# Will this change to a Trainium2 kernel pass its check?

The kernel runs 3 model parts in a row (fastc, vitl, phimoe) on the 8 cores of one Trainium2 chip. It is written with Tile and Bass and kept as a source tree under src/, which a build step joins into one file. The check builds it, runs it in the instruction-level simulator with the race detector on, and compares the outputs with a reference. The source before the change passes.

## The change

~~~diff
--- a/src/fastc/final.py
+++ b/src/fastc/final.py
@@ -6,10 +6,9 @@
 from src.vitl.config import EPS as NEXT_EPS
 from src.vitl.config import FIRST
 from src.vitl.config import OWN as NEXT_OWN
-def out(m, f, g, tick):
+def out(m, f, g, root):
     nc, dve = m.nc, m.dve
-    f.norm.part(m, g, 0, f.x[:, g, :], tick)
-    dve.wait(f.norm.measure(m, g, EPS))
+    dve.wait(root)
     mean, root = f.norm.rows_of(g)
     dve.wait(dve.did(nc.vector.scalar_tensor_tensor(f.x[:, g, :], f.x[:, g, :], mean, f.bc["g_out"][:, :], ALU.subtract, ALU.mult)))
     made = dve.did(nc.vector.scalar_tensor_tensor(f.y0[g][:, :], f.x[:, g, :], root, f.bc["b_out"][:, :], ALU.mult, ALU.add))
@@ -17,9 +16,11 @@
     return f.norm.measure(m, g, NEXT_EPS)
 def then_out(m, f):
     def tail(done, joins, between):
-        root = out(m, f, 0, joins[0]())
-        joins[1]()
+        f.norm.part(m, 0, 0, f.x[:, 0, :], joins[0]())
+        root, joined = out(m, f, 0, f.norm.measure(m, 0, EPS)), joins[1]()
         done.at(f.norm.apply(m, 0, f.y0[0][:, :], NEXT_EPS, root), f.norm.xn[0], f.y0[0], *f.bc.values())
+        f.norm.part(m, 1, 0, f.x[:, 1, :], joined)
+        f.norm.measure(m, 1, EPS)
     return tail
 def turn_out(m, f, g):
     with section(m, "turn_out") as done:
--- a/src/phimoe/leave.py
+++ b/src/phimoe/leave.py
@@ -8,7 +8,7 @@
         own.begin(done)
         for j in range(2):
             nc.tensor.matmul(ps[:, 128 * j : 128 * j + 128], lhsT=h.res[:, j, :], rhs=m.const.ident[:, :], start=j == 0, stop=False)
-        own.down(20)
+        own.down(28)
         by_half = h.mix_all[:, :, :].rearrange("p (v a) (h b) -> p a v h b", a=2, b=OWN)
         for a, (line, copy) in enumerate(((m.dve, nc.vector.tensor_copy), (act, nc.scalar.copy))):
             out = h.mixT[:, :, :].rearrange("p (v h) (a b) -> p a v h b", v=4, a=2)[:, a]
@@ -22,7 +22,7 @@
         act.did(nc.scalar.copy(out=h.y2[:, :], in_=ps))
         done.at(ready, h.res, h.mixT, h.wo, m.const.ident, m.arena.pairs[3])
         done.act = [h.y2, m.arena.pairs[3]]
-        own.down(12)
+        own.down(4)
         own.end()
 def mix_to_all(h):
     return to_all(h.mix_all[:, :, :], h.mix[:, :], "R p f -> S p R f")
--- a/src/phimoe/prepare.py
+++ b/src/phimoe/prepare.py
@@ -21,17 +21,18 @@
         pe.wait(self.tiles)
         dve.wait(pe.did(nc.tensor.matmul(ps, lhsT=h.tiles16[:, :, :].rearrange("b h c -> b (h c)"), rhs=m.const.ident[0:OWN, 0:OWN], start=True, stop=True)))
         dve.did(nc.vector.tensor_scalar(h.mask[:, :], ps, 1.0, 1e30, ALU.subtract, ALU.mult))
-def turn_keys(m, h):
+def turn_keys(m, h, blocks):
     nc, pe, act = m.nc, m.pe, m.act
     with section(m, "ph_keys") as done:
-        for j, b in enumerate((0, 1, 4, 5)):
+        for j in blocks:
+            b = j % 2
             ps = m.arena.bank16(b)
             for n in range(8):
                 t = nc.tensor.transpose(ps[:, n * 128 : n * 128 + 128], h.keys[:, 4 * j + n // 2, n % 2, :], m.const.ident[:, :])
             act.wait(pe.did(t))
             t = act.did(nc.scalar.copy(out=h.keys[:, 4 * j : 4 * j + 4, :, :].rearrange("p b t k -> p (b t k)"), in_=ps))
-            done.at(t, h.keys, m.arena.pairs[b // 2])
-        done.pe = [h.keys, m.const.ident, m.arena.pairs[0], m.arena.pairs[2]]
+            done.at(t, h.keys, m.arena.pairs[0])
+        done.pe = [h.keys, m.const.ident, m.arena.pairs[0]]
 def prepare(m, h):
     with section(m, "ph_prepare") as done:
         Constants(m, h).mask(m, h)
--- a/src/schedule.py
+++ b/src/schedule.py
@@ -46,7 +46,7 @@
         cc.send(to_next(f, v, 0))
         second_group(m, f)
         fold_bias_now(m, v)
-        turn_keys(m, h)
+        turn_keys(m, h, (0, 1))
         turn_out(m, f, 1)
         cc.send(to_next(f, v, 1))
 def vitl(m, f, v, h, stream, y0_all):
@@ -63,6 +63,7 @@
         cc.send(vl_attend.to_owners(v))
     store_rows(m, f, y0_all)
     prepare(m, h)
+    turn_keys(m, h, (2, 3))
     stream.start(16, behind=(v.mix_got,))
     own = Own(m, v)
     with opened(m, [h.last_got[:, :, :]], 1, "last") as cc:
--- a/src/vitl/enter.py
+++ b/src/vitl/enter.py
@@ -32,9 +32,10 @@
     if part:
         emit([m.arena.bank(4)[:, 0:64], m.arena.bank(5)[:, 0:64]], 1, 1, 16, as_comes(0, 64, 1), as_comes(2 * MANY, 64, 1))
 def values(m, v, ready, plan):
-    nc, pe = m.nc, m.pe
+    nc, pe, free = m.nc, m.pe, {}
     pe.wait(ready)
     for tiles, b, line in plan:
+        pe.wait(free.get(b))
         for n, t in enumerate(tiles):
             ps = m.arena.bank(b)[:, 128 * n : 128 * n + 128]
             add_row(m, ps, v.bv2[:, :], 0, 128)
@@ -43,7 +44,7 @@
         line.wait(pe.did(last))
         src = m.arena.bank(b)[:, 0 : 128 * len(tiles)].rearrange("p (a c) -> p a c", c=64)
         out = v.V[:, tiles[0] : tiles[-1] + 1, :, :].rearrange("p t h c -> p (t h) c")[:, :, 0:64]
-        line.did(nc.scalar.copy(out=out, in_=src) if line is m.act else nc.vector.tensor_copy(out=out, in_=src))
+        free[b] = line.did(nc.scalar.copy(out=out, in_=src) if line is m.act else nc.vector.tensor_copy(out=out, in_=src))
 def enter(m, v):
     nc, pe, act, dve = m.nc, m.pe, m.act, m.dve
     with section(m, "vl_enter_0") as done:
@@ -59,9 +60,12 @@
     with section(m, "vl_enter_1") as done:
         ready = collect(m, v, 1)
         queries_keys(m, v, 1)
-        values(m, v, ready, (((3, 4), 6, dve), ((5, 6), 7, act), ((7,), 0, dve)))
-        done.pe = [v.c_all[1], v.c, v.folded, v.bv2, m.const.pick, *m.arena.pairs]
-        done.act = [v.kT, v.V, v.bias, *m.arena.pairs[1:]]
-        done.dve = [v.qT, v.V, v.bias, m.arena.pairs[0], *m.arena.pairs[2:]]
+        done.at(act.now(), v.kT, v.bias, m.arena.pairs[1], m.arena.pairs[2])
+        done.at(dve.now(), v.qT, v.bias, m.arena.pairs[0], m.arena.pairs[2])
+        values(m, v, ready, (((3, 4), 6, dve), ((5, 6), 7, act), ((7,), 6, dve)))
+        done.at(pe.now(), *m.arena.pairs)
+        done.pe = [v.c_all[1], v.c, v.folded, v.bv2, m.const.pick]
+        done.act = [v.V, m.arena.pairs[3]]
+        done.dve = [v.V, m.arena.pairs[3]]
         done.pool = [v.c_all[1], v.c]
 
--- a/src/vitl/project.py
+++ b/src/vitl/project.py
@@ -21,7 +21,6 @@
         add_row(m, ps, v.b_o[:, cols], 0, 128)
         y0 = slice(cols.start % 512, (cols.stop - 1) % 512 + 1)
         nc.tensor.matmul(ps, lhsT=m.const.ident[:, :], rhs=v.xr[:, y0], start=False, stop=False)
-    keep_warm(m, 2)
     turner.flip(lambda k: v.mix_got[:, k, :], 8)
     mixT = turner.plain(v.mixT[:, :, :], 8)
     for c, (ps, cols) in enumerate(x):
~~~

## Review

src/schedule.py: in what order are turn_keys, prepare, enter, then_out and stream.start called around the changed lines?

~~~text
$ cat -n src/schedule.py | sed -n '1,80p'
1	from src.common.exchange import in_written_order, on_core_0, opened
2	from src.common.names import BF16, SP
3	from src.common.stream import Stream
4	from src.fastc import attend as fc_attend
5	from src.fastc.conv import conv
6	from src.fastc.config import EPS
7	from src.fastc.ffn import ffn, then_norm
8	from src.fastc.final import rows_plan, second_group, store_rows, then_out, to_next, turn_out
9	from src.fastc.qkv import queries_keys, to_heads, values, values_to_heads
10	from src.fastc.start import Meanwhile, load_small, other_diagonals, start
11	from src.fastc.state import Fastc
12	from src.phimoe import attend as ph_attend
13	from src.phimoe.leave import leave, mix_to_all, y2_of_all
14	from src.phimoe.prepare import prepare, turn_keys
15	from src.phimoe.rows import shares_to_all
16	from src.phimoe.state import Phimoe
17	from src.vitl import attend as vl_attend
18	from src.vitl.config import PIECES
19	from src.vitl.enter import enter
20	from src.vitl.fold import Fold, fold_bias_now
21	from src.vitl.last import last_mlp
22	from src.vitl.mlp import Own, rest
23	from src.vitl.project import last_to_all, project, turn_bias
24	from src.vitl.state import Vitl
25	def fastc(m, f, v, h, stream):
26	    start(m, f, stream)
27	    ffn(m, f, f.xin, "f1", f.f1up, f.f1down, Meanwhile(m, f), then_norm(m, f, EPS), 3)
28	    with opened(m, [f.qT[0:64, :], f.kT[0:64, :]], 2) as cc:
29	        queries_keys(m, f)
30	        cc.send(*to_heads(f))
31	    with opened(m, [f.V[:, :, 0:64]], 3, "values") as cc:
32	        values(m, f)
33	        cc.send(*values_to_heads(f))
34	    other_diagonals(m, f)
35	    stream.start(3, 4, 5, 6, behind=(f.kT, f.V))
36	    with opened(m, [f.mix_got[0:84, :, :]], 1) as cc:
37	        fc_attend.attend(m, f)
38	        cc.send(fc_attend.to_owners(f))
39	    stream.start(8, 9, behind=(f.mix_got,))
40	    load_small(m, f, v, h)
41	    with opened(m, [c[:, :, :, :] for c in v.c_all], 2) as cc:
42	        conv(m, f)
43	        stream.start(10, 11)
44	        ffn(m, f, f.x, "f2", f.f2up, f.f2down, Fold(m, v), then_out(m, f), 5)
45	        turn_out(m, f, 0)
46	        cc.send(to_next(f, v, 0))
47	        second_group(m, f)
48	        fold_bias_now(m, v)
49	        turn_keys(m, h)
50	        turn_out(m, f, 1)
51	        cc.send(to_next(f, v, 1))
52	def vitl(m, f, v, h, stream, y0_all):
53	    turn_bias(m, v)
54	    enter(m, v)
55	    stream.start(12, behind=v.c_all)
56	    plan, outs = rows_plan(f, v, y0_all)
57	    with opened(m, outs, 2, "aside") as cc:
58	        cc.point_to_point(m, plan, outs)
59	    stream.start(7, 13, 14)
60	    v.load_late(m)
61	    with opened(m, [v.mix_got[:, :, :]], 1) as cc:
62	        vl_attend.attend(m, v)
63	        cc.send(vl_attend.to_owners(v))
64	    store_rows(m, f, y0_all)
65	    prepare(m, h)
66	    stream.start(16, behind=(v.mix_got,))
67	    own = Own(m, v)
68	    with opened(m, [h.last_got[:, :, :]], 1, "last") as cc:
69	        project(m, v, h)
70	        last_to_all(m, h, cc)
71	    with opened(m, [h.shares[:, :, :]], 1) as cc:
72	        last_mlp(m, v, h, own)
73	        cc.send(shares_to_all(h))
74	    stream.start(17, 15, 18, behind=(h.shares,))
75	    return own
76	def phimoe(m, v, h, own):
77	    store = m.nc.sync.dma_start
78	    rows = m.outs[1][:, :].rearrange("(r p) f -> p r f", p=128)
79	    def y1_out(i):
80	        cols = slice(PIECES[i][0], PIECES[i][0] + PIECES[i][1])
~~~

Lines 44 to 65 of src/schedule.py show the order: ffn with then_out, turn_out 0, second_group, fold_bias_now, turn_keys, turn_out 1, then enter, attend, prepare. src/fastc/final.py: which joins, waits and group numbers stand in out, then_out, turn_out and second_group?

~~~text
$ cat -n src/fastc/final.py | sed -n '1,80p'
1	from src.common.engines import section
2	from src.common.exchange import on_core_0, to_all
3	from src.common.names import ALU, SP
4	from src.common.warm import keep_warm
5	from src.fastc.config import EPS, OWN, OWN_ROWS
6	from src.vitl.config import EPS as NEXT_EPS
7	from src.vitl.config import FIRST
8	from src.vitl.config import OWN as NEXT_OWN
9	def out(m, f, g, tick):
10	    nc, dve = m.nc, m.dve
11	    f.norm.part(m, g, 0, f.x[:, g, :], tick)
12	    dve.wait(f.norm.measure(m, g, EPS))
13	    mean, root = f.norm.rows_of(g)
14	    dve.wait(dve.did(nc.vector.scalar_tensor_tensor(f.x[:, g, :], f.x[:, g, :], mean, f.bc["g_out"][:, :], ALU.subtract, ALU.mult)))
15	    made = dve.did(nc.vector.scalar_tensor_tensor(f.y0[g][:, :], f.x[:, g, :], root, f.bc["b_out"][:, :], ALU.mult, ALU.add))
16	    f.norm.part(m, g, 0, f.y0[g][:, :], made)
17	    return f.norm.measure(m, g, NEXT_EPS)
18	def then_out(m, f):
19	    def tail(done, joins, between):
20	        root = out(m, f, 0, joins[0]())
21	        joins[1]()
22	        done.at(f.norm.apply(m, 0, f.y0[0][:, :], NEXT_EPS, root), f.norm.xn[0], f.y0[0], *f.bc.values())
23	    return tail
24	def turn_out(m, f, g):
25	    with section(m, "turn_out") as done:
26	        keep_warm(m, 4 if g else 1)
27	        ps = m.arena.bank16(6 + g)[:, 0:512].rearrange("p (k t) -> p k t", t=128)
28	        for k in range(4):
29	            t = m.nc.tensor.transpose(ps[:, k, :], f.norm.xn[g][:, k:512:4], m.const.ident[:, :])
30	        m.act.wait(m.pe.did(t))
31	        m.act.did(m.nc.scalar.copy(out=f.cT[g][:, :, :], in_=ps[:, :, OWN_ROWS[g]]))
32	        done.pe = [f.norm.xn[g], m.const.ident, m.const.pick, m.arena.pairs[0], m.arena.pairs[3]]
33	        done.act = [f.cT[g], m.arena.pairs[3]]
34	def second_group(m, f):
35	    with section(m, "second_group") as done:
36	        root = out(m, f, 1, None)
37	        done.at(f.norm.apply(m, 1, f.y0[1][:, :], NEXT_EPS, root), f.norm.xn[1], f.y0[1])
38	        done.dve = [f.x, *f.bc.values(), *f.norm.own()]
39	        done.pool = [f.norm.rstd, f.norm.mv, m.const.half]
40	def to_next(f, v, g):
41	    return to_all(v.c_all[g][:, :, :, :].rearrange("p r k t -> p r (k t)"), f.cT[g][:, :, :].rearrange("p k t -> p (k t)"), "R p f -> S p R f")
42	def rows_plan(f, v, y0_all):
43	    plan = [[] for _ in range(8)]
44	    for r in range(8):
45	        for g, own in enumerate(OWN_ROWS):
46	            first, src = OWN * r + 80 * g, f.y0[g]
47	            if r:
48	                plan[r].append((0, 0, y0_all[first : first + 80, :], src[own.start : own.stop, :]))
49	            t = max(first, FIRST)
50	            while t < first + 80:
51	                c, p = divmod(t - FIRST, NEXT_OWN)
52	                n = min(first + 80 - t, NEXT_OWN - p)
53	                plan[r].append((c, 1, v.xr[p : p + n, :], src[own.start + t - first : own.start + t - first + n, :]))
54	                t += n
55	    return plan, [y0_all[:, :], v.xr[:, :]]
56	def store_rows(m, f, y0_all):
57	    for _ in on_core_0(m, SP):
58	        for g, own in enumerate(OWN_ROWS):
59	            m.nc.sync.dma_start(out=m.outs[0][80 * g : 80 * g + 80, :], in_=f.y0[g][own.start : own.stop, :])
60	        m.nc.sync.dma_start(out=m.outs[0][OWN:, :], in_=y0_all[OWN:, :])
~~~

src/fastc/final.py line 36 calls out for group 1 with None, so the changed out starts with a wait on nothing, while the group 1 measure is made inside then_out. Where is the norm class with part, measure, rows_of, apply and own defined, and who calls them?

~~~text
$ grep -rnE 'def (part|measure|rows_of|apply|own|section|wait|did|at|now|keep_warm|bank|bank16)\(|\.measure\(|rows_of\(|norm\.part|norm\.apply' src
src/vitl/project.py:31:        v.norm.part(m, 0, c, ps, pe.did(last))
src/common/warm.py:8:def keep_warm(m, n, bank=0):
src/common/arena.py:10:    def at(self, name, shape, dtype):
src/common/arena.py:22:    def bank(self, i):
src/common/arena.py:24:    def bank16(self, i):
src/common/engines.py:5:    def did(self, ins):
src/common/engines.py:9:    def wait(self, *ticks):
src/common/engines.py:17:    def now(self):
src/common/engines.py:22:    def at(self, tick, *tensors):
src/common/engines.py:26:def section(m, name):
src/common/norms.py:13:    def part(self, m, g, c, x, ready):
src/common/norms.py:16:    def measure(self, m, g, eps):
src/common/norms.py:22:    def rows_of(self, g):
src/common/norms.py:24:    def apply(self, m, g, x, eps, root=None):
src/common/norms.py:25:        m.dve.wait(root or self.measure(m, g, eps))
src/common/norms.py:26:        return m.dve.did(m.nc.vector.tensor_scalar(self.xn[g][self.p, :], x, *self.rows_of(g), ALU.subtract, ALU.mult))
src/common/norms.py:28:        mean, root = self.rows_of(0)
src/common/norms.py:29:        m.dve.wait(self.measure(m, 0, eps))
src/common/norms.py:42:        root = self.measure(m, 0, eps)
src/common/norms.py:47:    def own(self):
src/fastc/final.py:11:    f.norm.part(m, g, 0, f.x[:, g, :], tick)
src/fastc/final.py:12:    dve.wait(f.norm.measure(m, g, EPS))
src/fastc/final.py:13:    mean, root = f.norm.rows_of(g)
src/fastc/final.py:16:    f.norm.part(m, g, 0, f.y0[g][:, :], made)
src/fastc/final.py:17:    return f.norm.measure(m, g, NEXT_EPS)
src/fastc/final.py:22:        done.at(f.norm.apply(m, 0, f.y0[0][:, :], NEXT_EPS, root), f.norm.xn[0], f.y0[0], *f.bc.values())
src/fastc/final.py:37:        done.at(f.norm.apply(m, 1, f.y0[1][:, :], NEXT_EPS, root), f.norm.xn[1], f.y0[1])
~~~

The list places part, measure, rows_of, apply and own in src/common/norms.py and did, wait, now, at and section in src/common/engines.py. Which tiles, columns and engines do part and measure write for group 0 and group 1?

~~~text
$ cat -n src/common/norms.py | sed -n '1,55p'
1	from src.common.names import ACT, ALU, BF16, F32
2	class Norm:
3	    def __init__(self, m, name, rows, groups, width, first=0):
4	        self.rows, self.groups, self.width, self.p = rows, groups, width, slice(first, first + rows)
5	        self.parts = 1 if width <= 512 else 3
6	        at = m.arena.at
7	        self.stats = at(name + "_stats", [128, groups, self.parts, 6], F32)
8	        self.mv = at(name + "_mv", [128, groups, 2], F32)
9	        self.rstd = at(name + "_rstd", [128, groups], F32)
10	        self.xn = [at(f"{name}_xn{g}", [128, width], BF16) for g in range(groups)]
11	    def clear(self, m):
12	        return m.pool.did(m.nc.gpsimd.memset(self.mv[:, :, :], 1.0))
13	    def part(self, m, g, c, x, ready):
14	        m.dve.wait(ready)
15	        self.last = m.dve.did(m.nc.vector.bn_stats(out=self.stats[self.p, g, c, :], in_=x))
16	    def measure(self, m, g, eps):
17	        nc, dve, pool, p = m.nc, m.dve, m.pool, self.p
18	        dve.wait(self.last)
19	        dve.wait(dve.did(nc.vector.bn_aggr(out=self.mv[p, g, :], in_=self.stats[p, g, :, :])))
20	        pool.wait(dve.did(nc.vector.tensor_scalar(self.mv[p, g, 1:2], self.mv[p, g, 1:2], eps, None, ALU.add)))
21	        return pool.did(nc.gpsimd.tensor_tensor(self.rstd[:, g : g + 1], self.mv[:, g, 1:2], m.const.half[:, 0:1], ALU.pow))
22	    def rows_of(self, g):
23	        return self.mv[self.p, g, 0:1], self.rstd[self.p, g : g + 1]
24	    def apply(self, m, g, x, eps, root=None):
25	        m.dve.wait(root or self.measure(m, g, eps))
26	        return m.dve.did(m.nc.vector.tensor_scalar(self.xn[g][self.p, :], x, *self.rows_of(g), ALU.subtract, ALU.mult))
27	    def by_both(self, m, x, eps, shift):
28	        mean, root = self.rows_of(0)
29	        m.dve.wait(self.measure(m, 0, eps))
30	        m.act.wait(m.dve.did(m.nc.vector.scalar_tensor_tensor(shift[self.p, :], mean, -1.0, root, ALU.mult, ALU.mult)))
31	        for ps, cols in x[1:]:
32	            second = m.dve.did(m.nc.vector.tensor_scalar(self.xn[0][self.p, cols], ps, mean, root, ALU.subtract, ALU.mult))
33	        ps, cols = x[0]
34	        first = m.act.did(m.nc.scalar.activation(out=self.xn[0][self.p, cols], in_=ps, func=ACT.Identity, scale=root, bias=shift[self.p, :]))
35	        return first, second
36	    def norm(self, m, g, x, eps, ready):
37	        self.part(m, g, 0, x, ready)
38	        return self.apply(m, g, x, eps)
39	    def norm_both(self, m, made, eps):
40	        x0, t = made[0]()
41	        self.part(m, 0, 0, x0, t)
42	        root = self.measure(m, 0, eps)
43	        x1, t1 = made[1]()
44	        first = self.apply(m, 0, x0, eps, root)
45	        self.part(m, 1, 0, x1, t1)
46	        return [first, self.apply(m, 1, x1, eps)]
47	    def own(self):
48	        return [self.stats, self.mv, self.rstd]
49	def in_turn(tiles, alone=False):
50	    half = tiles // 2
51	    return list(range(tiles)) if alone else [k for j in range(half) for k in (half + j, j)]
52	class Turner:
53	    def __init__(self, m, done, home, rows, p=None):
54	        self.m, self.done, self.home, self.rows, self.p, self.free = m, done, home, rows, p or slice(0, 128), {}
55	        self.pitch = self.p.stop - self.p.start
~~~

src/common/norms.py lines 16 to 21 put the last step of measure on pool, writing rstd. What does a wait on None do, and how does a section hand its ends to Tile for release of tiles?

~~~text
$ cat -n src/common/engines.py | sed -n '1,70p'
1	from contextlib import contextmanager
2	class Line:
3	    def __init__(self, sem, engine):
4	        self.engine, self.sem, self.n, self.seen = engine, sem, 0, {}
5	    def did(self, ins):
6	        ins.then_inc(self.sem, 1)
7	        self.n += 1
8	        return self, self.n
9	    def wait(self, *ticks):
10	        for tick in ticks:
11	            if tick is None:
12	                continue
13	            line, n = tick
14	            if self.seen.get(line, 0) < n:
15	                self.engine.wait_ge(line.sem, n)
16	                self.seen[line] = n
17	    def now(self):
18	        return self, self.n
19	class Done:
20	    def __init__(self):
21	        self.pe, self.act, self.dve, self.pool, self.more = [], [], [], [], {}
22	    def at(self, tick, *tensors):
23	        line, n = tick
24	        self.more.setdefault((line.sem, n), []).extend(tensors)
25	@contextmanager
26	def section(m, name):
27	    lines = {"pe": m.pe, "act": m.act, "dve": m.dve, "pool": m.pool}
28	    for line in lines.values():
29	        line.n, line.seen = 0, {}
30	    done, table = Done(), {}
31	    with m.tc.tile_critical(name=name, done=table):
32	        yield done
33	        for key, line in lines.items():
34	            tensors = getattr(done, key)
35	            assert line.n > 0 or not tensors, (name, key)
36	            if line.n:
37	                table.setdefault((line.sem, line.n), []).extend(whole(t) for t in tensors)
38	        for key, tensors in done.more.items():
39	            table.setdefault(key, []).extend(whole(t) for t in tensors)
40	def whole(t):
41	    return t[(slice(None),) * len(t.shape)]
42	class Banks:
43	    def __init__(self, m, banks):
44	        self.m, self.banks, self.turn, self.free = m, banks, 0, {}
45	    def take(self):
46	        b = self.banks[self.turn % len(self.banks)]
47	        self.turn += 1
48	        self.m.pe.wait(self.free.get(b))
49	        return b
50	    def give(self, b, tick):
51	        self.free[b] = tick
~~~

engines.py line 11 skips None, so the rstd read in second_group leans on the section boundary. Lines 26 to 39 reset the counts at each section and fill a done table by semaphore and count. Which pages in docs explain tile_critical, and what a section waits for at its start?

~~~text
$ grep -rnE 'tile_critical|critical' docs
(library or docs, not printed)
~~~

src/schedule.py line 44 passes then_out to ffn. In src/fastc/ffn.py, what do joins hold, what does joins[1] return, and what does the section's done table list for x and the norm's tiles?

~~~text
$ cat -n src/fastc/ffn.py | sed -n '1,80p'
1	from src.common.consts import add_row
2	from src.common.engines import Banks, section
3	from src.common.names import ACT, ALU
4	from src.common.norms import Turner, in_turn
5	from src.common.warm import keep_warm
6	from src.fastc.config import GROUPS, HIDDEN, ROWS
7	def add_bias(m, out, rows, r, n):
8	    return m.nc.tensor.matmul(out, lhsT=rows[:, :], rhs=m.const.ident[:, r : r + 1].to_broadcast([128, n]), start=False, stop=True)
9	def up_tiles(m, f, up, tag, hT, banks, among):
10	    nc, pe, act, ticks = m.nc, m.pe, m.act, []
11	    for t in range(16):
12	        b, w, c = banks.take(), up[t * len(up) // 16], (t // 4 * 512 + t % 4) % (HIDDEN // len(up))
13	        ps = m.arena.bank(b)[:, 0 : GROUPS * ROWS].rearrange("p (g t) -> p g t", g=GROUPS)
14	        for i, k in enumerate(in_turn(4)):
15	            pe.wait(hT[0][k], hT[1][k])
16	            last = nc.tensor.matmul(ps, lhsT=w[:, k, c : c + 509 : 4], rhs=f.hT[:, :, k, :], start=i == 0, stop=i == 3)
17	        act.wait(pe.did(last))
18	        ticks.append(act.did(nc.scalar.activation(out=f.hid[:, :, t, :], in_=ps, func=ACT.Silu, bias=f.b_up(tag, t))))
19	        banks.give(b, ticks[t])
20	        if t == 7:
21	            among()
22	    return ticks
23	def ffn(m, f, x, tag, up, down, meanwhile, tail, warm):
24	    nc, pe, act, s = m.nc, m.pe, m.act, f.norm
25	    rows, columns = 16 // len(down), f.early if tag == "f1" else f.late
26	    row, at = f.row("b_" + tag + "down")
27	    with section(m, "ffn_" + tag) as done:
28	        turner, hT = Turner(m, done, f.hT, ROWS), []
29	        for g in range(GROUPS):
30	            turner.flip(lambda k: s.xn[g][:, 128 * k : 128 * k + 128], 4)
31	            done.at(pe.now(), s.xn[g])
32	            if g == 0:
33	                meanwhile.before()
34	            keep_warm(m, 3 if g else warm, 3)
35	            hT.append(turner.scaled(f.hT[:, g, :, :], 4, lambda k: f.cols("g_" + tag, k), lambda k: f.cols("b_" + tag, k), alone=g == 0))
36	        meanwhile.emit()
37	        hid = up_tiles(m, f, up, tag, hT, Banks(m, (0, 1, 2, 3)), meanwhile.among)
38	        meanwhile.later(hid[1])
39	        done.at(pe.now(), f.hT, m.arena.pairs[0], m.arena.pairs[1])
40	        done.at(act.now(), m.arena.pairs[0], m.arena.pairs[1])
41	        made = []
42	        for g in range(GROUPS):
43	            ps = m.arena.bank(4 + g)[0:ROWS, :]
44	            add_row(m, ps, row, at, ROWS)
45	            for k in range(16):
46	                pe.wait(hid[k])
47	                last = nc.tensor.matmul(ps, lhsT=f.hid[:, g, k, :], rhs=down[k // rows][:, k % rows, :], start=False, stop=k == 15)
48	            made.append(pe.did(last))
49	        joins = [lambda g=g: join(m, f, done, x, g, made[g]) for g in range(GROUPS)]
50	        tail(done, joins, meanwhile.between)
51	        meanwhile.end()
52	        done.pe += [*up, *down, f.rows, m.const.ident, m.const.pick, f.hid, m.arena.pairs[2]]
53	        done.act += [columns.cols, f.hid, f.b_ups[tag]]
54	        done.dve += [f.x, *s.own(), columns.cols]
55	        done.pool += [s.rstd, s.mv, m.const.half]
56	        meanwhile.last(done)
57	def join(m, f, done, x, g, made):
58	    m.dve.wait(made)
59	    old, home = (x[g][:, :], x[g]) if isinstance(x, list) else (x[:, g, :], x)
60	    t = m.dve.did(m.nc.vector.scalar_tensor_tensor(f.x[:, g, :], m.arena.bank(4 + g)[0:ROWS, :], 0.5, old, ALU.mult, ALU.add))
61	    done.at(t, m.arena.pairs[2], home)
62	    return t
63	def then_norm(m, f, eps):
64	    def tail(done, joins, between):
65	        for g in range(GROUPS):
66	            done.at(f.norm.norm(m, g, f.x[:, g, :], eps, joins[g]()), f.norm.xn[g])
67	            if g == 0:
68	                between()
69	    return tail
~~~

src/fastc/ffn.py lines 52 to 56 list f.x and the norm's own tiles for dve at its end and rstd and mv for pool at its end. The docs search pointed to 02-tile.md lines 118 to 155 on critical sections. What exactly does a done entry release, and what does entry wait for?

~~~text
$ cat -n docs/trainium-docs/programming-models/02-tile.md | sed -n '114,172p'
(library or docs, not printed)
~~~

02-tile.md says that with done= Tile makes each instruction in a body wait until preceding uses of its own operands are over, and that a tile listed under several counts is done once each of them has been reached. The ffn lines leave pairs[0], pairs[1], pairs[2] released per engine. Next comes src/vitl/enter.py: which banks and pairs do queries_keys, values and the second section use, and which engines read or write each one?

~~~text
$ cat -n src/vitl/enter.py | sed -n '1,75p'
1	from src.common.consts import add_row
2	from src.common.engines import section
3	from src.common.names import ACT, ALU
4	from src.common.warm import keep_warm
5	MANY = 480
6	def in_order(t, part):
7	    return t[:, 64:1024].rearrange("p (r g t) -> p r g t", g=2, t=80)[:, :, part, :]
8	def collect(m, v, part):
9	    pool, g = m.pool, m.nc.gpsimd
10	    for k in range(4):
11	        t = pool.did(g.tensor_copy(out=v.c[:, k, MANY * part : MANY * part + MANY].rearrange("p (r t) -> p r t", t=80), in_=v.c_all[part][:, 2:8, k, :]))
12	    if part:
13	        t = pool.did(g.tensor_copy(out=v.c[:, :, 2 * MANY : 1024], in_=v.c_all[1][:, 1, :, 16:80]))
14	    return t
15	def queries_keys(m, v, part):
16	    nc, pe, act, dve = m.nc, m.pe, m.act, m.dve
17	    def emit(ps, first, cores, skip, to_q, to_k):
18	        for j, (line, out, to) in enumerate(((dve, v.qT, to_q), (act, v.kT, to_k))):
19	            rhs = v.c_all[part][:, first : first + cores, :, skip:80]
20	            for k in range(4):
21	                t = nc.tensor.matmul(ps[j], lhsT=v.folded[:, k, 128 * j : 128 * j + 128], rhs=rhs[:, :, k, :], start=k == 0, stop=k == 3)
22	            line.wait(pe.did(t))
23	            for h in range(2):
24	                p = slice(64 * h, 64 * h + 64)
25	                src, dst = ps[j][p, :].rearrange("p (r t) -> p r t", r=cores), to(out[0:64, h, :])
26	                if j:
27	                    act.did(nc.scalar.activation(out=dst, in_=src, func=ACT.Identity, bias=v.bias[p, j : j + 1]))
28	                else:
29	                    dve.did(nc.vector.tensor_scalar(dst, src, v.bias[p, j : j + 1], None, ALU.add))
30	    as_comes = lambda first, n, cores: lambda t: t[:, first : first + n].rearrange("p (r t) -> p r t", r=cores)
31	    emit([m.arena.bank(part)[:, 0:MANY], m.arena.bank(2 + part)[:, 0:MANY]], 2, 6, 0, lambda t: in_order(t, part), as_comes(MANY * part, MANY, 6))
32	    if part:
33	        emit([m.arena.bank(4)[:, 0:64], m.arena.bank(5)[:, 0:64]], 1, 1, 16, as_comes(0, 64, 1), as_comes(2 * MANY, 64, 1))
34	def values(m, v, ready, plan):
35	    nc, pe = m.nc, m.pe
36	    pe.wait(ready)
37	    for tiles, b, line in plan:
38	        for n, t in enumerate(tiles):
39	            ps = m.arena.bank(b)[:, 128 * n : 128 * n + 128]
40	            add_row(m, ps, v.bv2[:, :], 0, 128)
41	            for k in range(4):
42	                last = nc.tensor.matmul(ps, lhsT=v.c[:, k, 128 * t : 128 * t + 128], rhs=v.folded[:, k, 256:384], start=False, stop=k == 3)
43	        line.wait(pe.did(last))
44	        src = m.arena.bank(b)[:, 0 : 128 * len(tiles)].rearrange("p (a c) -> p a c", c=64)
45	        out = v.V[:, tiles[0] : tiles[-1] + 1, :, :].rearrange("p t h c -> p (t h) c")[:, :, 0:64]
46	        line.did(nc.scalar.copy(out=out, in_=src) if line is m.act else nc.vector.tensor_copy(out=out, in_=src))
47	def enter(m, v):
48	    nc, pe, act, dve = m.nc, m.pe, m.act, m.dve
49	    with section(m, "vl_enter_0") as done:
50	        act.did(nc.scalar.activation(out=v.rinv[:, 0:1], in_=m.const.half[:, 0:1], func=ACT.Exp))
51	        keep_warm(m, 3)
52	        ready = collect(m, v, 0)
53	        queries_keys(m, v, 0)
54	        values(m, v, ready, (((0, 1), 4, dve), ((2,), 6, act)))
55	        done.pe = [v.c_all[0], v.c, v.folded, v.bv2, m.const.ident, m.const.pick, *m.arena.pairs]
56	        done.act = [v.rinv, m.const.half, v.kT, v.V, v.bias, m.arena.pairs[1], m.arena.pairs[3]]
57	        done.dve = [v.qT, v.V, v.bias, m.arena.pairs[0], m.arena.pairs[2]]
58	        done.pool = [v.c_all[0], v.c]
59	    with section(m, "vl_enter_1") as done:
60	        ready = collect(m, v, 1)
61	        queries_keys(m, v, 1)
62	        values(m, v, ready, (((3, 4), 6, dve), ((5, 6), 7, act), ((7,), 0, dve)))
63	        done.pe = [v.c_all[1], v.c, v.folded, v.bv2, m.const.pick, *m.arena.pairs]
64	        done.act = [v.kT, v.V, v.bias, *m.arena.pairs[1:]]
65	        done.dve = [v.qT, v.V, v.bias, m.arena.pairs[0], *m.arena.pairs[2:]]
66	        done.pool = [v.c_all[1], v.c]
~~~

src/schedule.py lines 49 and 65 set turn_keys and prepare in order. Now src/phimoe/prepare.py: what do turn_keys and prepare read, and which banks do they take?

~~~text
$ cat -n src/phimoe/prepare.py | sed -n '1,75p'
1	from src.common.engines import section
2	from src.common.names import ALU
3	from src.phimoe.config import OWN
4	class Constants:
5	    def __init__(self, m, h):
6	        nc, dve, pool, c = m.nc, m.dve, m.pool, m.const
7	        g, r = nc.vector, h.cols.n - 2
8	        cos, sin = h.cols.cols[:, r : r + 1], h.cols.cols[:, r + 1 : r + 2]
9	        pool.did(nc.gpsimd.tensor_copy(out=h.ident32[:, :], in_=c.ident[:, :]))
10	        for t, value in ((h.avg, 1 / 1024), (h.root, 1.0)):
11	            pool.did(nc.gpsimd.memset(t[:, :], value))
12	        dve.did(g.memset(h.ones[:, :], 1.0))
13	        for j in range(4):
14	            self.tiles = dve.did(g.tensor_copy(out=h.tiles16[:, j, :], in_=c.ident[0:OWN, 0:OWN]))
15	        dve.wait(h.cols.turn(m, 5))
16	        dve.wait(dve.did(g.tensor_scalar(h.rot[:, :], c.ident[:, :], cos, None, ALU.mult)))
17	        dve.did(g.tensor_scalar(h.rot[0:64, 64:128], c.ident[0:64, 0:64], sin[0:64, :], None, ALU.mult))
18	        dve.did(g.tensor_scalar(h.rot[64:128, 0:64], c.minus[64:128, 64:128], sin[64:128, :], None, ALU.mult))
19	    def mask(self, m, h):
20	        nc, pe, dve, ps = m.nc, m.pe, m.dve, m.arena.bank(4)[0:64, 0:OWN]
21	        pe.wait(self.tiles)
22	        dve.wait(pe.did(nc.tensor.matmul(ps, lhsT=h.tiles16[:, :, :].rearrange("b h c -> b (h c)"), rhs=m.const.ident[0:OWN, 0:OWN], start=True, stop=True)))
23	        dve.did(nc.vector.tensor_scalar(h.mask[:, :], ps, 1.0, 1e30, ALU.subtract, ALU.mult))
24	def turn_keys(m, h):
25	    nc, pe, act = m.nc, m.pe, m.act
26	    with section(m, "ph_keys") as done:
27	        for j, b in enumerate((0, 1, 4, 5)):
28	            ps = m.arena.bank16(b)
29	            for n in range(8):
30	                t = nc.tensor.transpose(ps[:, n * 128 : n * 128 + 128], h.keys[:, 4 * j + n // 2, n % 2, :], m.const.ident[:, :])
31	            act.wait(pe.did(t))
32	            t = act.did(nc.scalar.copy(out=h.keys[:, 4 * j : 4 * j + 4, :, :].rearrange("p b t k -> p (b t k)"), in_=ps))
33	            done.at(t, h.keys, m.arena.pairs[b // 2])
34	        done.pe = [h.keys, m.const.ident, m.arena.pairs[0], m.arena.pairs[2]]
35	def prepare(m, h):
36	    with section(m, "ph_prepare") as done:
37	        Constants(m, h).mask(m, h)
38	        done.pe = [h.cols.rows, h.tiles16, m.const.ident, m.arena.pairs[2]]
39	        done.dve = [h.ones, h.cols.cols, h.mask, h.rot, h.tiles16, m.const.ident, m.const.minus, m.arena.pairs[2]]
40	        done.pool = [h.ident32, h.avg, h.root, m.const.ident]
~~~

The change gives the second half of the key turns a later place. Where in src/phimoe is h.keys, or any tile named keys, allocated, loaded or read?

~~~text
$ grep -rnE 'keys\b' src/phimoe
src/phimoe/state.py:15:        self.keys, self.values = (m.arena.on("ph_" + n, [128, OWN, 2, 128], BF16, FIXED_AT + b) for n, b in (("keys", 0), ("values", 8192)))
src/phimoe/state.py:60:        for t, k in ((self.keys, "phimoe_k_past"), (self.values, "phimoe_v_past")):
src/phimoe/prepare.py:24:def turn_keys(m, h):
src/phimoe/prepare.py:26:    with section(m, "ph_keys") as done:
src/phimoe/prepare.py:30:                t = nc.tensor.transpose(ps[:, n * 128 : n * 128 + 128], h.keys[:, 4 * j + n // 2, n % 2, :], m.const.ident[:, :])
src/phimoe/prepare.py:32:            t = act.did(nc.scalar.copy(out=h.keys[:, 4 * j : 4 * j + 4, :, :].rearrange("p b t k -> p (b t k)"), in_=ps))
src/phimoe/prepare.py:33:            done.at(t, h.keys, m.arena.pairs[b // 2])
src/phimoe/prepare.py:34:        done.pe = [h.keys, m.const.ident, m.arena.pairs[0], m.arena.pairs[2]]
src/phimoe/attend.py:16:            last = nc.tensor.matmul(by_key[:, t, :, b], lhsT=h.keys[:, b, t, :], rhs=q[:, :, b], start=True, stop=True)
src/phimoe/attend.py:66:        done.at(m.pe.now(), m.const.ident, h.shares, h.avg, h.ones, h.diag, h.xT, h.sq, h.hT, h.wq, h.wk, h.wv, h.rot, h.raw, h.qk, h.keys, h.sT, h.ident32,
~~~

Outside turn_keys, the reader of h.keys found is src/phimoe/attend.py line 16. Does the check confirm that the changed kernel passes?

## Verdict

1. Group 1 norm: part and measure move into ffn_f2. The part waits on joins[1], a dve tick. second_group then waits on None, but ffn.py lines 54 and 55 list f.x, stats, mv and rstd for dve's end and rstd and mv for pool's end. With done=, Tile holds an instruction of second_group until preceding uses of its operands are over (02-tile.md line 153), which closes the rstd read and the mv overwrite.
2. Keys: each block is transposed and copied in place (prepare.py lines 27 to 33), so blocks 2 and 3 are still turned once. Both sections list h.keys and pairs[0]; the reader found is ph attend line 16.
3. enter: bank 6 is rewritten by tile 7, and the new free[6] wait covers the dve read. The early kT, qT and pair counts follow the last act and dve steps of queries_keys; pairs[3] and V stay at the ends.
4. leave: 28 + 4 equals 20 + 12.
5. The weightiest risk, step 1, comes out ordered.

Forecast: passes.

## The check

~~~text
tile_stack_fastc_vitl_phimoe.py: 39 modules, 1999 lines
Relative error of output 0 in the simulator: 3.701e-03
Relative error of output 1 in the simulator: 4.550e-03
Relative error of output 2 in the simulator: 5.666e-03
1 passed
~~~

## What the pass rests on

The check passed with relative errors of 3.701e-03, 4.550e-03 and 5.666e-03. The changed plan in src/vitl/enter.py sends tile 7 to bank 6, which tiles 3 and 4 use earlier in that plan. Is the new pe wait on free[6] what keeps tile 7's matmuls behind the dve read of bank 6?

In vl_enter_1 the plan uses bank 6 twice, first for tiles 3 and 4, copied to v.V by dve, then for tile 7. The line pe.wait(free.get(b)) in values makes pe wait for that dve copy before add_row overwrites columns 0 to 128 of the bank. Pe's other wait in values is on the pool tick. Without the line nothing orders the dve read and the pe writes, so the race detector should report a RaceCondition on bank 6, in pairs[3].

~~~diff
--- a/src/vitl/enter.py
+++ b/src/vitl/enter.py
@@ -35,7 +35,6 @@
     nc, pe, free = m.nc, m.pe, {}
     pe.wait(ready)
     for tiles, b, line in plan:
-        pe.wait(free.get(b))
         for n, t in enumerate(tiles):
             ps = m.arena.bank(b)[:, 128 * n : 128 * n + 128]
             add_row(m, ps, v.bv2[:, :], 0, 128)
~~~

Data race: the simulator should stop with a RaceCondition between the dve copy of bank 6 for tiles 3 and 4 and the pe write of tile 7 into bank 6, in section vl_enter_1.

~~~text
tile_stack_fastc_vitl_phimoe.py: 39 modules, 1998 lines
E   concourse.bass_interp.WorkerRaceCondition: Worker process crashed during simulation: 1 (exit code 1), 2 (exit code 1), 3 (exit code 1), 4 (exit code 1), 5 (exit code 1), 6 (exit code 1), 7 (exit code 1), 8 (exit code 1)
E   Worker 1 raised bass_rust.PsumBankConflict: PSUM bank conflict (core 0): PE WRITE(banks67) and the earlier DVE READ(banks67) both use PSUM bank 6, partitions 0-31, and nothing orders them: the earlier instruction is DVE instruction #221 and engine PE is only synchronized with DVE instructions through #216. Two engines may not access one 2048-byte PSUM bank within the same 32-partition quadrant at the same time, reads included and whether or not their bytes overlap (here partitions 0-127 on DVE and 0-127 on PE): the bank is one single-ported RAM per partition and the hardware does not arbitrate. On trn2 the NEFF runs to completion and NRT reports TRAINIUM_NC_ERROR_TYPE_PSUM_COLLISION (NRT_EXEC_COMPLETED_WITH_ERR, code 1004), a colliding read can return corrupted data and a colliding Activation or DVE write is mostly dropped; measured for every pairing of a PE write, an Activation read or write and a DVE read or write in one block, clean across quadrants and across banks. Order the two with a semaphore wait, or put them on different banks. (neuron-cc's scheduler fences such pairs, 
E   Prior Instruction I-2382 : DVE TensorCopy wait:S[did_act]>=138 out=[dt.bfloat16@timed_kernel/vl_V_182_set+396:[[1056, 128], [66, 4], [1, 64]]] in=[dt.float32@banks67_set:[[1024, 128], [1, 256]]]  update:S[did_dve]++1 layer=timed_kernel
E   Current Instruction I-2395 :  PE Matmult out=[dt.float32@banks67_set:[[1024, 128], [1, 128]]] in=[dt.bfloat16@timed_kernel/vl_bv2_175_set:[[128, 128], [1, 128]], dt.bfloat16@timed_kernel/pick_96_set:[[672, 128], [1, 128]]] start_tensor_calc=True stop_tensor_calc=False tile_size=(128, 128) tile_position=(0, 0)  layer=timed_kernel
E   Prior READ AP: PhysicalAccessPattern(ap=[[1024, 128], [1, 256]], offset=0, dtype=dt.float32, dynamic_ap_info=None, memref='banks67', memsetref='banks67_set', shape_register=None, bass_ap=None)
E   Current WRITE AP: PhysicalAccessPattern(ap=[[1024, 128], [1, 128]], offset=0, dtype=dt.float32, dynamic_ap_info=None, memref='banks67', memsetref='banks67_set', shape_register=None, bass_ap=None)
E   Prior Instruction Traceback:
E     File "test_sim_stack_fastc_vitl_phimoe.py", line 1161, in test_tile_stack_fastc_vitl_phimoe
E       _rtest()
E     File "test_sim_stack_fastc_vitl_phimoe.py", line 867, in test_tile_stack_fastc_vitl_phimoe
E       _ret = tile_stack_fastc_vitl_phimoe_kernel(tc, ins, outs)
E     File "src/main.py:12, in tile_stack_fastc_vitl_phimoe_kernel
E       schedule__run(common_machine__Machine(tc, ins, outs))
E     File "src/schedule.py:108, in schedule__run
E       schedule__phimoe(m, v, h, schedule__vitl(m, f, v, h, stream, y0_all))
E     File "src/schedule.py:54, in schedule__vitl
E       vitl_enter__enter(m, v)
E     File "src/vitl/enter.py:64, in vitl_enter__enter
E       vitl_enter__values(m, v, ready, (((3, 4), 6, dve), ((5, 6), 7, act), ((7,), 6, dve)))
E     File "src/vitl/enter.py:46, in vitl_enter__values
E       free[b] = line.did(nc.scalar.copy(out=out, in_=src) if line is m.act else nc.vector.tensor_copy(out=out, in_=src))
E   Current Instruction Traceback:
E     File "test_sim_stack_fastc_vitl_phimoe.py", line 1161, in test_tile_stack_fastc_vitl_phimoe
E       _rtest()
E     File "test_sim_stack_fastc_vitl_phimoe.py", line 867, in test_tile_stack_fastc_vitl_phimoe
E       _ret = tile_stack_fastc_vitl_phimoe_kernel(tc, ins, outs)
E     File "src/main.py:12, in tile_stack_fastc_vitl_phimoe_kernel
E       schedule__run(common_machine__Machine(tc, ins, outs))
E     File "src/schedule.py:108, in schedule__run
E       schedule__phimoe(m, v, h, schedule__vitl(m, f, v, h, stream, y0_all))
E     File "src/schedule.py:54, in schedule__vitl
E       vitl_enter__enter(m, v)
E     File "src/vitl/enter.py:64, in vitl_enter__enter
E       vitl_enter__values(m, v, ready, (((3, 4), 6, dve), ((5, 6), 7, act), ((7,), 6, dve)))
E     File "src/vitl/enter.py:40, in vitl_enter__values
E       common_consts__add_row(m, ps, v.bv2[:, :], 0, 128)
E     File "src/common/consts.py:26, in common_consts__add_row
E       return m.nc.tensor.matmul(out, lhsT=m.const.pick[:, j, 0:n], rhs=rows, start=first, stop=last)
E   (The other workers' errors are in this exception's `raised`, and on stderr.)
1 failed
~~~

## Why

In src/vitl/enter.py, the changed plan of vl_enter_1 gives bank 6, in pairs[3], first to value tiles 3 and 4 and then to tile 7. The tick of DVE's copy into v.V is kept as free[6], and pe.wait(free.get(b)) holds PE's add_row for tile 7 behind that copy. With that wait the check passed. With that line alone removed, worker 1 raised PsumBankConflict: DVE's read was instruction #221, and PE was synchronized with DVE only through #216. The runs do not isolate the moved group 1 norm, the split turn_keys, the earlier done counts, the own.down counts or the dropped keep_warm.

In this plan, tile 7's matmuls held in the reused bank 6 behind DVE's copy; they failed in bank 6 without that wait.

Read before the verdict: src/schedule.py:1-80, src/fastc/final.py:1-80, src/common/norms.py:1-55, src/common/engines.py:1-70, src/fastc/ffn.py:1-80, docs/trainium-docs/programming-models/02-tile.md:114-172, src/vitl/enter.py:1-75, src/phimoe/prepare.py:1-75.
